# Will this change to a Trainium2 kernel pass its check?

The kernel runs 3 model parts in a row (tinyllama, hgrn, minicpm2) on the 8 cores of one Trainium2 chip. It is written with Tile and Bass and kept as a source tree under src/, which a build step joins into one file. The check builds it, runs it in the instruction-level simulator with the race detector on, and compares the outputs with a reference. The source before the change passes.

## The change

~~~diff
--- a/src/hgrn/ffn_out.py
+++ b/src/hgrn/ffn_out.py
@@ -3,7 +3,7 @@
 from src.hgrn.config import BLOCKS, OWN, T
 def ffn_out(cx, s, i, slot, *free):
     p = s.p
-    w, here = cx.stream.get("wd2")
+    w, here = cx.stream.get("h_wd")
     hid = [p.hid[i][:, T * k : T * k + T] for k in range(BLOCKS)]
     s.parts[i] = yield from send_partial(cx, f"half{i}", p.stage[slot], p.parts[i], groups_of(OWN), hid, [w[:, k, :] for k in range(BLOCKS)], here, s.hid[i], *free)
 def finish(cx, s, i):
--- a/src/hgrn/weights.py
+++ b/src/hgrn/weights.py
@@ -11,7 +11,7 @@
         Load("yu_half", [128, 12, 2 * HALF], []),
         Load("yuf", [128, 12, 3 * OWN], yuf),
         Load("h_wgu", [128, 12, 2 * FF], paired(ins["w_mgate"], 0, FF, OWN) + paired(ins["w_mup"], FF, FF, OWN)),
-        Load("wd2", [128, 4, D], plain(ins["w_mdown"])),
+        Load("h_wd", [128, 4, D], plain(ins["w_mdown"])),
     ]
 def vectors(ins):
     return [("h_" + n, ins[n]) for n in ("g_a", "b_u", "b_f", "g_m")]
--- a/src/schedule.py
+++ b/src/schedule.py
@@ -38,11 +38,14 @@
     tl, hl, ml = t_weights.loads(cx, ti), h_weights.loads(hi), m_weights.loads(mi)
     t.x1all, t.y0T, h.mixed, h.x1all, h.parts, m.seen = {}, {}, {}, {}, {}, {}
     rotary = lambda: t_weights.rotary(cx, t.p)
-    cx.stream = Stream(cx, [*tl[:6], rotary, *tl[6:-1], gate(t.x1all, 1), tl[-1], *hl[:-1], gate(t.y0T, 0), hl[-1], *ml[:2], gate(h.mixed, 1), *ml[2:]])
+    t.mixed = {}
+    order = [*tl[:6], rotary, *tl[6:-3], gate(t.mixed, 0), tl[-3], gate(t.mixed, 1), tl[-2], gate(t.x1all, 0), tl[-1]]
+    order += [gate(t.x1all, 1), *hl[:-2], gate(t.x1all, 2), *hl[-2:], *ml[:2], gate(h.mixed, 1), *ml[2:]]
+    cx.stream = Stream(cx, order)
     t.p = t_plan.plan(cx)
     h.p = h_plan.plan(cx, t.p)
     m.p = m_plan.plan(cx, h.p)
-    for s, names in ((t, "r hT projected turned v qkT p_read pT_read attended mixT mixed x1 x1_turned hid parts down y0 y0all"), (h, "s x1 x1_turned hid y1 y1all")):
+    for s, names in ((t, "r hT projected turned v qkT p_read pT_read attended mixT x1 x1_turned hid parts down y0 y0all"), (h, "s x1 x1_turned hid y1 y1all")):
         for n in names.split():
             setattr(s, n, {})
     t.glu_done, t.next = None, h.p
@@ -120,7 +123,7 @@
     run(ins[2])
     h_out.send_rows(cx, h, 0)
     run(h_out.ffn_out(cx, h, 2, 1, *cx.exchange.ends("half0")))
-    cx.stream.free("wd2", cx.pe.now())
+    cx.stream.free("h_wd", cx.pe.now())
 def decode_attention(cx, h, m):
     keys = m_cache.turn_keys(cx, m)
     for _ in range(5):
--- a/src/tinyllama/ffn_out.py
+++ b/src/tinyllama/ffn_out.py
@@ -5,14 +5,16 @@
 from src.tinyllama.config import HALF, NEXT, REST, T, WHOLE
 def ffn_out(cx, s, i):
     p = s.p
-    w, here = cx.stream.get("wd")
+    w = [cx.stream.get(f"wd{j}") for j in range(3)]
     hid = [p.hid[i][:, T * k : T * k + T] for k in range(WHOLE)] + [p.hid[i][0:HALF, T * WHOLE : T * WHOLE + T]]
-    rows = [w[:, k, :] for k in range(WHOLE)] + [w[0:HALF, WHOLE, :]]
+    rows = [w[k // 2][0][:, k % 2, :] for k in range(WHOLE)] + [w[2][0][0:HALF, 1, :]]
+    here = [mark for _, mark in w]
     slot = (2, 0, 1)[i]
-    s.parts[i] = yield from send_partial(cx, f"part{i}", p.stage[slot], p.parts[i], groups_of(NEXT, REST), hid, rows, here, s.hid[i], s.attended[2], *cx.exchange.ends("mix"))
+    s.parts[i] = yield from send_partial(cx, f"part{i}", p.stage[slot], p.parts[i], groups_of(NEXT, REST), hid, rows, *here, s.hid[i], s.attended[2], *cx.exchange.ends("mix"))
     s.down[i] = cx.pe.now()
     if i == 2:
-        cx.stream.free("wd", s.down[i])
+        for j in range(3):
+            cx.stream.free(f"wd{j}", s.down[i])
 def finish(cx, s, i):
     nc, p = cx.nc, s.p
     bank, m = add_parts(cx, p.parts[i], slice(0, T), s.parts[i])
--- a/src/tinyllama/weights.py
+++ b/src/tinyllama/weights.py
@@ -10,6 +10,8 @@
     qkv = [Load(n, [128, 16, w], [(lambda t: t[:].rearrange("p (g j) n -> p g (j n)", j=STEP), view(n))]) for n, w in (("w_q", QUERY), ("w_k", KEYS), ("w_v", KEYS))]
     gu = [Load(n, [128, 16, FF], _rows_of_x1(ins[n])) for n in ("w_gate", "w_up")]
     down = ins["w_down"][0 : 128 * WHOLE, :].rearrange("(k p) n -> p k n", p=128)
+    wd = [Load(f"wd{j}", [128, 2, D], [(lambda t: t[:], down[:, 2 * j : 2 * j + 2, :])]) for j in range(2)]
+    wd.append(Load("wd2", [128, 2, D], [(lambda t: t[:, 0, :], down[:, 4, :]), (lambda t: t[0:HALF, 1, :], ins["w_down"][128 * WHOLE : FF, :])]))
     return [
         *x,
         *qkv,
@@ -17,7 +19,7 @@
         Pad(5632),
         *gu,
         Load("gu_half", [128, 16, 2 * HALF], []),
-        Load("wd", [128, WHOLE + 1, D], [(lambda t: t[:, 0:WHOLE, :], down), (lambda t: t[0:HALF, WHOLE, :], ins["w_down"][128 * WHOLE : FF, :])]),
+        *wd,
     ]
 def _rows_of_x1(w):
     out = [(lambda t: t[:].rearrange("p (c h) n -> p c h n", h=2)[:, :, 0], w[0:NEXT_D, :].rearrange("(c r) n -> r c n", r=NEXT)[0:128])]
~~~

## Review

The diff splits the tile wd into wd0, wd1 and wd2, renames the later wd2 to h_wd and moves gates in the stream order. Where in src/ are Stream, Load, Pad and gate defined and used?

~~~text
$ grep -rnE 'Stream\(|class Load|class Pad|Pad\(|gate\(|stream\.(get|free|fill|[a-z_]+)' src
src/minicpm2/output.py:7:    w, here = cx.stream.get("wo3")
src/minicpm2/output.py:11:    cx.stream.free("wo3", m)
src/minicpm2/values.py:6:    v, here = cx.stream.get("v3")
src/minicpm2/values.py:28:    cx.stream.free("v3", m)
src/minicpm2/project.py:11:    w, here = cx.stream.get("wqkv3")
src/minicpm2/project.py:18:    cx.stream.free("wqkv3", m)
src/minicpm2/ffn.py:10:    w, here = cx.stream.get("wgu3")
src/minicpm2/ffn.py:19:    cx.stream.free("wgu3", m)
src/minicpm2/ffn.py:31:    w, here = cx.stream.get("wd3")
src/minicpm2/ffn.py:34:    cx.stream.free("wd3", m)
src/minicpm2/cache.py:8:    k, here = cx.stream.get("k3")
src/minicpm2/scores.py:8:    k, _ = cx.stream.get("k3")
src/minicpm2/scores.py:25:    cx.stream.free("k3", m)
src/schedule.py:41:    cx.stream = Stream(cx, [*tl[:6], rotary, *tl[6:-1], gate(t.x1all, 1), tl[-1], *hl[:-1], gate(t.y0T, 0), hl[-1], *ml[:2], gate(h.mixed, 1), *ml[2:]])
src/schedule.py:55:    cx.stream.advance()
src/schedule.py:123:    cx.stream.free("wd2", cx.pe.now())
src/common/stream.py:2:class Load:
src/common/stream.py:11:class Pad:
src/tinyllama/ffn_out.py:8:    w, here = cx.stream.get("wd")
src/tinyllama/ffn_out.py:15:        cx.stream.free("wd", s.down[i])
src/tinyllama/output.py:8:    w, here = cx.stream.get("wo")
src/tinyllama/output.py:12:        cx.stream.free("wo", cx.pe.now())
src/tinyllama/project.py:11:        w, here = cx.stream.get(n)
src/tinyllama/project.py:16:            cx.stream.free(n, m)
src/tinyllama/weights.py:17:        Pad(5632),
src/tinyllama/ffn_in.py:6:    half, room = cx.stream.get("gu_half")
src/tinyllama/ffn_in.py:8:        w, here = cx.stream.get(n)
src/tinyllama/ffn_in.py:13:        half, _ = cx.stream.get("gu_half")
src/tinyllama/ffn_in.py:15:    w, here = cx.stream.get(("w_gate", "w_up")[b % 2])
src/tinyllama/ffn_in.py:42:            cx.stream.free(load, marks[2 * WHOLE])
src/tinyllama/entry.py:7:    x, here = cx.stream.get(f"x{i}")
src/tinyllama/entry.py:21:    cx.stream.free(f"x{i}", m, squared)
src/hgrn/ffn_out.py:6:    w, here = cx.stream.get("wd2")
src/hgrn/gates.py:7:    w, here = cx.stream.get("yuf")
src/hgrn/gates.py:8:    half, room = cx.stream.get("yu_half")
src/hgrn/gates.py:14:    w, here = cx.stream.get("yuf")
src/hgrn/gates.py:15:    half, _ = cx.stream.get("yu_half")
src/hgrn/gates.py:37:        cx.stream.free("yuf", marks[4])
src/hgrn/gates.py:38:        cx.stream.free("yu_half", marks[4])
src/hgrn/output.py:8:    w, here = cx.stream.get("wo2")
(43 lines in all)
~~~

The stream classes sit in src/common/stream.py and the order is built at src/schedule.py:41; the definition of gate was not in the lines shown. How does the stream place a Load in SBUF, wait for old owners, and treat a gate?

~~~text
$ cat -n src/common/stream.py | sed -n '1,80p'
1	from src.common.order import Mark
2	class Load:
3	    def __init__(self, name, shape, pieces):
4	        self.name, self.shape, self.pieces = name, shape, pieces
5	        self.after, self.freed, self.mark, self.tile = [], None, None, None
6	    def bytes(self):
7	        n = 2
8	        for x in self.shape[1:]:
9	            n *= x
10	        return -(-n // 32) * 32
11	class Pad:
12	    def __init__(self, size):
13	        self.size = size
14	class Gate:
15	    def __init__(self, mark):
16	        self.mark = mark
17	class Stream:
18	    SEMS = 14
19	    def __init__(self, cx, loads):
20	        self.cx, self.queue = cx, [x for x in loads if not isinstance(x, Pad)]
21	        self.loads = {x.name: x for x in loads if isinstance(x, Load)}
22	        self.sems = [cx.tc.alloc_semaphore(f"stream{k}") for k in range(self.SEMS)]
23	        self.counts, self.sent = [0] * self.SEMS, 0
24	        size = cx.arena.end["ring"] - cx.arena.start["ring"]
25	        head, live = 0, []
26	        for x in loads:
27	            if isinstance(x, Pad):
28	                head += x.size
29	            if not isinstance(x, Load):
30	                continue
31	            if head + x.bytes() > size:
32	                head = 0
33	            lo, hi = head, head + x.bytes()
34	            x.after = [y for a, b, y in live if a < hi and lo < b]
35	            left = [(a, min(b, lo), y) for a, b, y in live if a < lo] + [(max(a, hi), b, y) for a, b, y in live if b > hi]
36	            live = left + [(lo, hi, x)]
37	            x.tile = cx.arena.tile("ring", x.name, x.shape, at=lo)
38	            head = hi
39	    def advance(self):
40	        cx, nc = self.cx, self.cx.nc
41	        while self.queue and self._may_go(self.queue[0]):
42	            x = self.queue.pop(0)
43	            if isinstance(x, Gate):
44	                cx.hold(nc.sync, x.mark())
45	                continue
46	            if callable(x):
47	                x()
48	                continue
49	            if not x.pieces:
50	                x.mark = [m for y in x.after for m in y.freed]
51	                continue
52	            k = self.sent % self.SEMS
53	            self.sent += 1
54	            if self.counts[k]:
55	                cx.hold(nc.sync, Mark(self.sems[k], self.counts[k]))
56	            for y in x.after:
57	                cx.hold(nc.sync, *y.freed)
58	            for part, source in x.pieces:
59	                source = source(nc.sync) if callable(source) else source
60	                nc.sync.dma_start(out=part(x.tile), in_=source).then_inc(self.sems[k], 16)
61	                self.counts[k] += 16
62	            x.mark = Mark(self.sems[k], self.counts[k])
63	    def _may_go(self, x):
64	        return x.mark() is not None if isinstance(x, Gate) else callable(x) or all(y.freed is not None for y in x.after)
65	    def get(self, name):
66	        self.advance()
67	        x = self.loads[name]
68	        assert x.mark is not None, f"{name} has not been sent for"
69	        return x.tile, x.mark
70	    def free(self, name, *marks):
71	        self.loads[name].freed = marks
72	        self.advance()
~~~

The stream places loads in a ring, wraps to 0 when a load does not fit, waits for the overlapping earlier loads still live there to be freed, and a gate blocks later loads until its mark exists. What are the exact TinyLlama loads and their sizes after the change?

~~~text
$ cat -n src/tinyllama/weights.py | sed -n '1,70p'
1	from concourse import bass
2	from src.common.order import Mark
3	from src.common.rows import plain
4	from src.common.stream import Load, Pad
5	from src.common.types import ALU
6	from src.tinyllama.config import D, FF, HALF, KEYS, NEXT, NEXT_D, OWN, QUERY, REST, STEP, T, TILES, WHOLE
7	def loads(cx, ins):
8	    x = [Load(f"x{i}", [128, D], [(lambda t: t[:], ins["x"][T * i : T * i + T, :])]) for i in range(TILES)]
9	    view = lambda n: ins[n].rearrange("(g p j) n -> p g (j n)", p=128, j=STEP)
10	    qkv = [Load(n, [128, 16, w], [(lambda t: t[:].rearrange("p (g j) n -> p g (j n)", j=STEP), view(n))]) for n, w in (("w_q", QUERY), ("w_k", KEYS), ("w_v", KEYS))]
11	    gu = [Load(n, [128, 16, FF], _rows_of_x1(ins[n])) for n in ("w_gate", "w_up")]
12	    down = ins["w_down"][0 : 128 * WHOLE, :].rearrange("(k p) n -> p k n", p=128)
13	    return [
14	        *x,
15	        *qkv,
16	        Load("wo", [128, 2, D], plain(ins["w_o"])),
17	        Pad(5632),
18	        *gu,
19	        Load("gu_half", [128, 16, 2 * HALF], []),
20	        Load("wd", [128, WHOLE + 1, D], [(lambda t: t[:, 0:WHOLE, :], down), (lambda t: t[0:HALF, WHOLE, :], ins["w_down"][128 * WHOLE : FF, :])]),
21	    ]
22	def _rows_of_x1(w):
23	    out = [(lambda t: t[:].rearrange("p (c h) n -> p c h n", h=2)[:, :, 0], w[0:NEXT_D, :].rearrange("(c r) n -> r c n", r=NEXT)[0:128])]
24	    for c in range(8):
25	        for h, row in enumerate((NEXT * c + 128, NEXT_D + REST * c)):
26	            out.append((lambda t, c=c, h=h: t[64 * h : 64 * h + 64, 2 * c + 1], w[row : row + REST, :]))
27	    return out
28	def gain_pieces(ins):
29	    return [(slice(0, 4), slice(0, 512), ins["g_a"].rearrange("(g n) -> g n", g=4))]
30	def own_pieces(cx, ins):
31	    g = ins["g_m"]
32	    return [
33	        (0, slice(0, 128), lambda e: g[bass.ds(cx.pid(e) * NEXT, 128)]),
34	        (1, slice(0, 64), lambda e: g[bass.ds(cx.pid(e) * NEXT + 128, 64)]),
35	        (1, slice(64, 128), lambda e: g[bass.ds(cx.pid(e) * REST + NEXT_D, 64)]),
36	    ]
37	def own_columns(cx, p):
38	    pool, sem = cx.nc.gpsimd, cx.tc.alloc_semaphore("xown_in")
39	    x, pid = cx.inputs("tinyllama")["x"].rearrange("(i p) n -> p i n", p=T), cx.pid(cx.nc.gpsimd)
40	    pool.dma_start(out=p.xown[:, :, 0:NEXT], in_=x[:, :, bass.ds(pid * NEXT, NEXT)]).then_inc(sem, 16)
41	    pool.dma_start(out=p.xown[:, :, NEXT:OWN], in_=x[:, :, bass.ds(pid * REST + NEXT_D, REST)]).then_inc(sem, 16)
42	    p.xown_in = Mark(sem, 32)
43	def rotary(cx, p):
44	    ins, sem = cx.inputs("tinyllama"), cx.tc.alloc_semaphore("tinyllama_rotary")
45	    for j, n in enumerate(("cos", "sin")):
46	        cx.nc.sync.dma_start(out=p.cs[:, :, j, :], in_=ins[n].rearrange("(i p) e -> p i e", p=128)).then_inc(sem, 16)
47	    p.cs_in = Mark(sem, 32)
48	def shape_rotary(cx, p):
49	    dve = cx.nc.vector
50	    cx.hold(dve, p.cs_in)
51	    for h in range(2):
52	        cx.dve.tick(dve.tensor_copy(p.cos[:, :, 32 * h : 32 * h + 32], p.cs[:, :, 0, :]))
53	        p.ready = cx.dve.tick(dve.tensor_scalar(p.sin[:, :, 32 * h : 32 * h + 32], p.cs[:, :, 1, :], (-1.0, 1.0)[h], None, ALU.mult))
~~~

The second group of loads in the stream order is HGRN's, which the change renames in part. What are the HGRN loads, their shapes and their order?

~~~text
$ cat -n src/hgrn/weights.py | sed -n '1,40p'
1	from src.common.order import Mark
2	from src.common.rows import paired, plain
3	from src.common.stream import Load
4	from src.common.types import ALU
5	from src.hgrn.config import D, FF, HALF, OWN
6	def loads(ins):
7	    yuf = [x for j, n in enumerate(("w_y", "w_u", "w_f")) for x in paired(ins[n], OWN * j, OWN, OWN)]
8	    out = [(lambda t: t[:, 0, :], ins["w_o"][0:128, :]), (lambda t: t[0:HALF, 1, :], ins["w_o"][128:OWN, :])]
9	    return [
10	        Load("wo2", [128, 2, D], out),
11	        Load("yu_half", [128, 12, 2 * HALF], []),
12	        Load("yuf", [128, 12, 3 * OWN], yuf),
13	        Load("h_wgu", [128, 12, 2 * FF], paired(ins["w_mgate"], 0, FF, OWN) + paired(ins["w_mup"], FF, FF, OWN)),
14	        Load("wd2", [128, 4, D], plain(ins["w_mdown"])),
15	    ]
16	def vectors(ins):
17	    return [("h_" + n, ins[n]) for n in ("g_a", "b_u", "b_f", "g_m")]
18	def bias(cx, p):
19	    sem = cx.tc.alloc_semaphore("b_o2_in")
20	    cx.nc.gpsimd.dma_start(out=p.b_o[:], in_=cx.inputs("hgrn")["b_o"][:].partition_broadcast(128)).then_inc(sem, 16)
21	    p.b_o_in = Mark(sem, 16)
22	def forget_bias(cx, s):
23	    cx.hold(cx.nc.vector, s.vectors.ready)
24	    s.b_f = cx.dve.tick(cx.nc.vector.tensor_scalar(s.p.b_f[:], s.vectors.col("h_b_f", 2), 1.5, 0.5, ALU.add, ALU.mult))
~~~

The stream size is taken from the arena region named ring in src/common/stream.py:24. Where are the ring bounds, the gate dictionaries mixed and x1all, and the configuration constants set?

~~~text
$ grep -rnE '"ring"|\.mixed|\.x1all|^[A-Z_, 0-9]+ = ' src
src/minicpm2/config.py:1:N, FIRST = 24, 104
src/minicpm2/config.py:2:D, OWN, HALF = 1536, 192, 64
src/minicpm2/config.py:3:K_TILES = 12
src/minicpm2/config.py:4:E, GROUPS, PAIRS, BLOCKS, PAST = 64, 3, 12, 5, 640
src/minicpm2/config.py:5:ROWS = N * GROUPS
src/minicpm2/config.py:6:QKV = (GROUPS + 2) * E
src/minicpm2/config.py:7:FF, FF_BLOCKS, FF_ROWS = 480, 4, 120
src/minicpm2/config.py:8:SCORE_SCALE, RESIDUAL_SCALE = 0.125, 0.194
src/minicpm2/output.py:18:    s.x1all = cx.exchange.gather("x13", p.xall[1][:], p.xm[1][:], end, stat)
src/minicpm2/ffn.py:12:    joined = join_halves(cx, x[:], N, N, s.x1all)
src/minicpm2/ffn.py:13:    r = gathered_root(cx, p.cols[0:N, 0:3], x[:], 8, D, N, s.x1all)
src/minicpm2/ffn.py:17:        m = cx.pe.tick(chain(cx, bank.f[0:N, 0:FF], [(t, w[:, k, FF * h : FF * h + FF]) for k, t in enumerate(operand(x))], {0: [*free, here, s.x1all], 8: [joined]}))
src/minicpm2/scores.py:5:PARTS = ((0, 512), (512, PAST + 1 - 512))
src/schedule.py:39:    t.x1all, t.y0T, h.mixed, h.x1all, h.parts, m.seen = {}, {}, {}, {}, {}, {}
src/schedule.py:41:    cx.stream = Stream(cx, [*tl[:6], rotary, *tl[6:-1], gate(t.x1all, 1), tl[-1], *hl[:-1], gate(t.y0T, 0), hl[-1], *ml[:2], gate(h.mixed, 1), *ml[2:]])
src/common/arena.py:2:AREAS = {
src/common/arena.py:4:    "ring": 121600,
src/common/stream.py:18:    SEMS = 14
src/common/stream.py:24:        size = cx.arena.end["ring"] - cx.arena.start["ring"]
src/common/stream.py:37:            x.tile = cx.arena.tile("ring", x.name, x.shape, at=lo)
src/common/consts.py:4:MASKED = -(2.0**100)
src/common/exchange.py:4:    ARRIVALS = 16
src/common/types.py:2:F32, BF16, I32, U8 = mybir.dt.float32, mybir.dt.bfloat16, mybir.dt.int32, mybir.dt.uint8
src/common/types.py:3:ACT, ALU, AX = mybir.ActivationFunctionType, mybir.AluOpType, mybir.AxisListType
src/common/types.py:4:EPS = 1e-6
src/common/types.py:5:CORES = 8
src/tinyllama/config.py:1:TOKENS, TILES, T = 384, 3, 128
src/tinyllama/config.py:2:D, OWN, NEXT, REST = 2048, 256, 192, 64
src/tinyllama/config.py:3:NEXT_D = 8 * NEXT
src/tinyllama/config.py:4:HEADS, E = 4, 64
src/tinyllama/config.py:5:QUERY, KEYS = HEADS * E, E
src/tinyllama/config.py:6:QKV = QUERY + 2 * KEYS
src/tinyllama/config.py:7:FF, WHOLE, HALF = 704, 5, 64
src/tinyllama/config.py:8:STEP = 4
src/tinyllama/config.py:9:SCORE_SCALE = 0.125
src/tinyllama/output.py:10:    s.mixed[i] = yield from send_partial(cx, f"mix{i}", p.stage[i % 2], p.mixed[i], groups_of(NEXT, REST), lhs, [w[:, k, :] for k in range(2)], here, s.mixT[i], *cx.exchange.ends(f"mix{i - 2}"))
src/tinyllama/output.py:15:    bank, m = add_parts(cx, p.mixed[i], slice(0, T), s.mixed[i])
src/tinyllama/output.py:25:    s.x1all[i] = cx.exchange.gather(f"x1{i}", p.x1all[i][:], p.x1m[i][:], end, stat)
src/tinyllama/plan.py:27:    p.mixed = [tile("mix", f"mixed{i}", [128, 8, 256]) for i in three]
src/tinyllama/plan.py:28:    p.x1all = [tile("entry", f"x1all{i}", [128, 8, 258]) for i in three]
(59 lines in all)
~~~

src/common/arena.py:4 gives the ring 121600 bytes. The diff and src/tinyllama/config.py:2 give wd0 to wd2 8192 bytes each, together the 24576 of wd; t.mixed[i] comes from send_partial, whose kind of mark is not yet known. Open hazards: mixed and x1all semaphores reused or waited late on sync, a blocked sync queue, ring bytes. How does the exchange use semaphores and engines?

~~~text
$ cat -n src/common/exchange.py | sed -n '1,80p'
1	from src.common.order import Mark
2	from src.common.types import F32, I32
3	class Exchange:
4	    ARRIVALS = 16
5	    def __init__(self, cx):
6	        self.cx, self.sent = cx, []
7	    def gather(self, name, every, mine, *after):
8	        return self._send(name, every, mine, after, repeat="R p f -> S p R f")
9	    def scatter(self, name, every, mine, *after):
10	        return self._send(name, every, mine, after, rearrange="R p (S f) -> S p R f")
11	    def _send(self, name, every, mine, after, **pattern):
12	        cx, pool = self.cx, self.cx.nc.gpsimd
13	        arrived, done = (cx.tc.alloc_semaphore(f"{name}_{end}") for end in ("in", "out"))
14	        cx.hold(pool, *after)
15	        pool.remote_dma_broadcast_einops(every.bitcast(I32), mine.bitcast(I32), remote_sem=arrived, local_sem=done, **pattern)
16	        end = Mark(done, pool.remote_dma_broadcast_local_sem_inc)
17	        self.sent.append((name, end))
18	        return Mark(arrived, self.ARRIVALS)
19	    def open(self):
20	        cx, t = self.cx, self.cx.consts.minus_half
21	        every = cx.arena.tile("const", "hello", [128, 8, 1], F32)
22	        self.opened = self.gather("hello", every[:], t[:], cx.consts.half_ready)
23	    def ends(self, *kinds):
24	        return [end for name, end in self.sent if name.startswith(kinds)]
25	    def finish(self):
26	        self.cx.hold(self.cx.nc.gpsimd, self.opened, *self.ends(""))
~~~

src/common/exchange.py allocates an arrival semaphore for each send and returns a mark of 16 on it. The grep on mixed named src/tinyllama/output.py:10 as the writer of t.mixed through send_partial. Where are send_partial and add_parts defined?

~~~text
$ grep -rnE 'def |nc\.sync|\.sync\b' src/common
src/common/norm.py:2:def squares(cx, junk, x, out, *after):
src/common/norm.py:6:def inverse_root(cx, out, mean, ss, width, *after):
src/common/norm.py:12:def gathered_root(cx, cols, every, slots, width, n, *after):
src/common/norm.py:19:def row(cx, out, scale, *after):
src/common/reduce.py:2:def groups_of(own, rest=0):
src/common/reduce.py:7:def send_partial(cx, name, stage, every, groups, lhs, weights, *after):
src/common/reduce.py:27:def add_parts(cx, every, rows, arrived):
src/common/arena.py:13:    def __init__(self, arena, tensor):
src/common/arena.py:15:    def __getitem__(self, key):
src/common/arena.py:22:    def __init__(self, banks):
src/common/arena.py:24:    def take(self):
src/common/arena.py:26:    def give(self, bank, *marks):
src/common/arena.py:29:    def __init__(self, nc, stack):
src/common/arena.py:40:    def tile(self, area, name, shape, dtype=BF16, at=None):
src/common/arena.py:47:    def reuse(self, area, at=0):
src/common/arena.py:49:def _product(xs):
src/common/stream.py:3:    def __init__(self, name, shape, pieces):
src/common/stream.py:6:    def bytes(self):
src/common/stream.py:12:    def __init__(self, size):
src/common/stream.py:15:    def __init__(self, mark):
src/common/stream.py:19:    def __init__(self, cx, loads):
src/common/stream.py:39:    def advance(self):
src/common/stream.py:44:                cx.hold(nc.sync, x.mark())
src/common/stream.py:55:                cx.hold(nc.sync, Mark(self.sems[k], self.counts[k]))
src/common/stream.py:57:                cx.hold(nc.sync, *y.freed)
src/common/stream.py:59:                source = source(nc.sync) if callable(source) else source
src/common/stream.py:60:                nc.sync.dma_start(out=part(x.tile), in_=source).then_inc(self.sems[k], 16)
src/common/stream.py:63:    def _may_go(self, x):
src/common/stream.py:65:    def get(self, name):
src/common/stream.py:70:    def free(self, name, *marks):
src/common/order.py:4:    def __init__(self, cx, name):
src/common/order.py:6:    def tick(self, inst):
src/common/order.py:10:    def now(self):
src/common/order.py:13:    def __init__(self, cx):
src/common/order.py:15:    def __call__(self, engine, *marks):
src/common/order.py:23:def run(*stages):
src/common/order.py:27:def step(*stages):
src/common/order.py:30:def pause(gaps):
src/common/order.py:33:def weave(main, *others):
src/common/rows.py:1:def plain(w, cols=None, p=128):
(75 lines in all)
~~~

The list of definitions placed send_partial and add_parts in src/common/reduce.py:7 and 27. On which instruction do the here marks and the weights' waits land, and what does send_partial return?

~~~text
$ cat -n src/common/reduce.py | sed -n '1,45p'
1	from src.common.types import ACT
2	def groups_of(own, rest=0):
3	    out = [(slice(2 * own * j, 2 * own * (j + 1)), lambda t, j=j: t[:, 2 * j : 2 * j + 2, 0:own], own) for j in range(4)]
4	    if rest:
5	        out.append((slice(8 * own, 8 * (own + rest)), lambda t: t[:, :, own : own + rest], rest))
6	    return out
7	def send_partial(cx, name, stage, every, groups, lhs, weights, *after):
8	    nc, pe, ends = cx.nc, cx.nc.tensor, []
9	    for j, (cols, part, shape) in enumerate(groups):
10	        bank, free = cx.arena.wide.take()
11	        cx.hold(pe, *free, *after)
12	        width = cols.stop - cols.start
13	        for k, (lhsT, w) in enumerate(zip(lhs, weights)):
14	            inst = pe.matmul(bank.f[:, 0:width], lhsT, w[:, cols], start=k == 0, stop=k == len(lhs) - 1)
15	        m = cx.pe.tick(inst)
16	        src = bank.f[:, 0:width].rearrange("p (c n) -> p c n", n=shape)
17	        if j % 2:
18	            cx.hold(nc.vector, m, *after)
19	            end = cx.dve.tick(nc.vector.tensor_copy(part(stage), src))
20	        else:
21	            cx.hold(nc.scalar, m, *after)
22	            end = cx.act.tick(nc.scalar.activation(part(stage), src, ACT.Copy))
23	        cx.arena.wide.give(bank, end)
24	        ends.append(end)
25	        yield
26	    return cx.exchange.scatter(name, every[:], stage[:].rearrange("p c n -> p (c n)"), *ends)
27	def add_parts(cx, every, rows, arrived):
28	    pe, n = cx.nc.tensor, every.shape[2]
29	    bank, free = cx.arena.wide.take()
30	    cx.hold(pe, *free, arrived, cx.consts.ready)
31	    for c in range(8):
32	        inst = pe.matmul(bank.f[0 : rows.stop - rows.start, 0:n], cx.consts.eye[:, rows], every[:, c, :], start=c == 0, stop=c == 7)
33	    return bank, cx.pe.tick(inst)
~~~

send_partial returns a scatter arrival mark. Open: without the y0T gate h_wd depends on w_gate being freed correctly. Does src/tinyllama/ffn_in.py:42 free w_gate after its last reader?

~~~text
$ cat -n src/tinyllama/ffn_in.py | sed -n '1,60p'
1	from src.common.glu import glu_columns
2	from src.common.norm import gathered_root, row
3	from src.common.pipes import chain
4	from src.tinyllama.config import D, FF, HALF, T, WHOLE
5	def join_columns(cx, s):
6	    half, room = cx.stream.get("gu_half")
7	    for j, n in enumerate(("w_gate", "w_up")):
8	        w, here = cx.stream.get(n)
9	        cx.hold_pool(here, *room)
10	        s.half = cx.pool.tick(cx.nc.gpsimd.tensor_copy(half[:, :, HALF * j : HALF * j + HALF], w[:, :, 128 * WHOLE : FF]))
11	def _block(cx, s, b):
12	    if b == 2 * WHOLE:
13	        half, _ = cx.stream.get("gu_half")
14	        return (lambda k: half[:, k, :]), s.half
15	    w, here = cx.stream.get(("w_gate", "w_up")[b % 2])
16	    c = 128 * (b // 2)
17	    return (lambda k: w[:, k, c : c + 128]), here
18	def ffn_in(cx, s, i):
19	    nc, p = cx.nc, s.p
20	    x, arrived = p.x1all[i], s.x1all[i]
21	    cols = p.cols[:, 24 + 3 * (i % 2) : 27 + 3 * (i % 2)]
22	    r = gathered_root(cx, cols, x[:], 8, D, 128, arrived)
23	    x_tiles = [x[:, k // 2, T * (k % 2) : T * (k % 2) + T] for k in range(16)]
24	    g, u, rest = (cx.arena.wide.take() for _ in range(3))
25	    marks = {}
26	    for b in range(2 * WHOLE + 1):
27	        block, here = _block(cx, s, b)
28	        (bank, free), at = ((g, u)[b % 2], b // 2) if b < 8 else (rest, b - 8)
29	        waits = [*free, here, arrived]
30	        marks[b] = cx.pe.tick(chain(cx, bank.f[:, T * at : T * at + T], [(block(k), x_tiles[k]) for k in range(16)], {0: waits}))
31	        if b == 1:
32	            line = row(cx, p.row[i][:], cols[:, 2:3], r)
33	        if b == 7:
34	            blocks = lambda v: v.rearrange("p (b t) -> p b t", t=T)
35	            read, s.glu_done = glu_columns(cx, p.glu, blocks(p.hid[i][:, 0:512]), blocks(g[0].f), blocks(u[0].f), p.row[i][:], 4, 128, marks[7], line, s.glu_done)
36	            cx.arena.wide.give(g[0], read)
37	            cx.arena.wide.give(u[0], read)
38	        if b < 2 * WHOLE:
39	            yield
40	    if i == 2:
41	        for load in ("w_gate", "w_up", "gu_half"):
42	            cx.stream.free(load, marks[2 * WHOLE])
43	    f, hid, one = rest[0].f, p.hid[i], lambda v: v.unsqueeze(1)
44	    glu_columns(cx, p.glu, one(hid[:, 512:640]), one(f[:, 0:128]), one(f[:, 128:256]), p.row[i][:], 1, 128, marks[10], line, s.glu_done)
45	    read, s.glu_done = glu_columns(cx, p.glu, one(hid[0:64, 640:768]), one(f[0:64, 256:384]), one(f[64:128, 256:384]), p.row[i][:], 1, 64, cx.dve.now())
46	    cx.arena.wide.give(rest[0], read)
47	    s.hid[i] = s.glu_done
~~~

marks[2 * WHOLE] at src/tinyllama/ffn_in.py:42 follows all the PE blocks. Two more DMA loads shift the 14 semaphores of src/common/stream.py:18 by two places from the HGRN loads on, so semaphores are reused earlier: x0 and x1 own stream semaphores 0 and 1, which the change hands to h_wgu and h_wd. Which engines wait for x0 and x1, and do the marks passed to free at src/tinyllama/entry.py:21 cover them?

~~~text
$ cat -n src/tinyllama/entry.py | sed -n '1,40p'
1	from src.common.norm import inverse_root, squares
2	from src.common.pipes import turn
3	from src.common.types import ALU
4	from src.tinyllama.config import D, STEP
5	def entry(cx, s, i):
6	    nc, p = cx.nc, s.p
7	    x, here = cx.stream.get(f"x{i}")
8	    s.hT[i] = []
9	    for half in range(2):
10	        k0 = 8 * half
11	        cols = [512 * (k // STEP) + k % STEP for k in range(k0, k0 + 8)]
12	        bank, m = turn(cx, [(lambda h, k=k: h[:, 128 * k : 128 * k + 128], x[:, c : c + 512 - STEP + 1 : STEP]) for k, c in enumerate(cols)], here)
13	        gain = s.gains.cols[:, k0 : k0 + 8].unsqueeze(2).to_broadcast([128, 8, 128])
14	        cx.hold(nc.vector, m, s.gains.ready)
15	        end = cx.dve.tick(nc.vector.tensor_tensor(p.hT[i][:, k0 : k0 + 8, :], bank.h.rearrange("p (k t) -> p k t", t=128), gain, ALU.mult))
16	        cx.arena.small.give(bank, end)
17	        s.hT[i].append(end)
18	    ss, mean, r = (p.cols[:, 3 * i + j : 3 * i + j + 1] for j in range(3))
19	    squared = squares(cx, p.wide_junk[:], x[:], ss, here)
20	    s.r[i] = inverse_root(cx, r, mean, ss, D, squared)
21	    cx.stream.free(f"x{i}", m, squared)
~~~

x0 to x2 are freed with both waiters' marks. Which engine does squares, which waits for x0 to x2, use and mark?

~~~text
$ cat -n src/common/norm.py | sed -n '1,30p'
1	from src.common.types import ACT, ALU, AX, EPS, F32
2	def squares(cx, junk, x, out, *after):
3	    cx.hold(cx.nc.scalar, cx.squared, *after)
4	    cx.squared = cx.act.tick(cx.nc.scalar.activation(junk, x, ACT.Square, accum_out=out))
5	    return cx.squared
6	def inverse_root(cx, out, mean, ss, width, *after):
7	    nc, n = cx.nc, out.shape[0]
8	    cx.hold(nc.vector, *after)
9	    m = cx.dve.tick(nc.vector.tensor_scalar(mean, ss, 1.0 / width, EPS, ALU.mult, ALU.add))
10	    cx.hold_pool(m, cx.consts.ready)
11	    return cx.pool.tick(nc.gpsimd.tensor_tensor(out, mean, cx.consts.minus_half[0:n], ALU.pow))
12	def gathered_root(cx, cols, every, slots, width, n, *after):
13	    nc = cx.nc
14	    pitch = every.shape[2] // 2
15	    parts = every[0:n].rearrange("p c f -> p (c f)").bitcast(F32).rearrange("p (c f) -> p f c", f=pitch)[:, pitch - 1, 0:slots]
16	    cx.hold(nc.vector, *after)
17	    m = cx.dve.tick(nc.vector.tensor_reduce(cols[:, 0:1], parts, AX.X, ALU.add))
18	    return inverse_root(cx, cols[:, 2:3], cols[:, 1:2], cols[:, 0:1], width, m)
19	def row(cx, out, scale, *after):
20	    nc = cx.nc
21	    bank, free = cx.arena.small.take()
22	    cx.hold(nc.tensor, *free, cx.consts.ready, *after)
23	    m = cx.pe.tick(nc.tensor.matmul(bank.f[:, 0:128], scale.to_broadcast([128, 128]), cx.consts.eye32[:], start=True, stop=True))
24	    cx.hold(nc.scalar, m)
25	    end = cx.act.tick(nc.scalar.activation(out, bank.f[:, 0:128], ACT.Copy))
26	    cx.arena.small.give(bank, end)
27	    return end
~~~

Turn got the x mark at src/tinyllama/entry.py:12. On which engine do turn and chain hold their waits and tick?

~~~text
$ grep -rnE 'def |hold|tick|return' src/common/pipes.py
2:def warm(cx, count, rhs, *after):
4:    cx.hold(cx.nc.tensor, *free, *after)
7:    cx.arena.wide.give(bank, cx.pe.tick(inst))
8:def chain(cx, out, pairs, waits=None):
12:            cx.hold(pe, *waits[k])
14:    return inst
15:def turn(cx, blocks, *after):
18:    cx.hold(pe, *free, cx.consts.ready, *after)
23:    return bank, cx.pe.tick(inst)
24:def turn_out(cx, x, width, out, gains, *after):
28:    cx.hold(nc.scalar, mark)
31:        end = cx.act.tick(inst)
33:    return end
~~~

src/common/norm.py:3 and src/common/pipes.py:18 show that x loads are waited for on ACT and PE. The question left for the check is whether the whole changed kernel builds, runs clean and matches the reference.

## Verdict

1. Change: wd becomes three loads of 8192 bytes, HGRN's wd2 becomes h_wd, gates on t.mixed and x1all 0 and 2 enter, and the y0T gate leaves.
2. Bytes: 3 * 8192 = 24576, the size of wd, so later offsets stay. h_wgu covers 13824 to 38400 and h_wd 38400 to 50688. stream.py:34 and 56 make h_wd wait for w_gate, freed by PE's last block (ffn_in.py:42), which also follows the Pool copy through s.half.
3. Reads: send_partial holds all three wd marks; row indices k // 2 and k % 2 match the pieces loaded, and the unwritten quarter of wd2 (partitions 64 to 127 of index 1) is not read.
4. Gates: mixed comes from scatter, x1all from gather, each with its own semaphore and 16 arrivals. Their sends stand on Pool and need only loads ahead of the gates on sync, so no cycle appears. t.mixed is no longer reset.
5. Semaphores (weighs most): 16 DMA loads precede MiniCPM2's, so h_wgu and h_wd reuse those of x0 and x1. The ACT and PE waiters are covered by free(m, squared), held by sync for yuf.

Forecast: passes.

## The check

~~~text
tile_stack_tinyllama_hgrn_minicpm2.py: 44 modules, 1466 lines
Relative error of output 0 in the simulator: 4.346e-03
Relative error of output 1 in the simulator: 6.054e-03
Relative error of output 2 in the simulator: 5.971e-03
1 passed
~~~

## What the pass rests on

The changed kernel passed with relative errors of 4.346e-03, 6.054e-03 and 5.971e-03. Without the y0T gate, h_wd is kept off w_gate's bytes by the mark that src/tinyllama/ffn_in.py:42 hands to free. Where does the library raise RaceCondition, and where does it report a read as potentially conflicting?

~~~text
$ grep -rnE 'RaceCondition|potentially conflicting' lib/concourse
(library or docs, not printed)
~~~

The grep pointed to lib/concourse/race_detector.pyi:41 and 42 for RaceCondition and SemaphoreRace and printed no line for the read message. The question for this run is whether an early free mark on w_gate alone, with w_up and gu_half left as they were, makes the kernel fail, and with which message.

With the y0T gate gone, sync sends h_wd into bytes 38400 to 50688, where w_gate lies, as soon as PE reaches the mark passed to free at src/tinyllama/ffn_in.py:42. That mark, marks[2 * WHOLE] of tile 2, follows the last read of w_gate. If w_gate is freed with marks[0] instead, sync waits just for the first block, and h_wd's DMA is unordered with PE's reads in blocks 2, 4, 6 and 8 of tile 2. The race detector should likely report a data race.

~~~diff
--- a/src/tinyllama/ffn_in.py
+++ b/src/tinyllama/ffn_in.py
@@ -39,7 +39,7 @@
             yield
     if i == 2:
         for load in ("w_gate", "w_up", "gu_half"):
-            cx.stream.free(load, marks[2 * WHOLE])
+            cx.stream.free(load, marks[0 if load == "w_gate" else 2 * WHOLE])
     f, hid, one = rest[0].f, p.hid[i], lambda v: v.unsqueeze(1)
     glu_columns(cx, p.glu, one(hid[:, 512:640]), one(f[:, 0:128]), one(f[:, 128:256]), p.row[i][:], 1, 128, marks[10], line, s.glu_done)
     read, s.glu_done = glu_columns(cx, p.glu, one(hid[0:64, 640:768]), one(f[0:64, 256:384]), one(f[64:128, 256:384]), p.row[i][:], 1, 64, cx.dve.now())
~~~

The build should succeed; the run likely stops with RaceCondition between h_wd's DMA write on sync and a PE read of w_gate, or else with a potentially conflicting read of w_gate.

~~~text
tile_stack_tinyllama_hgrn_minicpm2.py: 44 modules, 1466 lines
E   concourse.bass_interp.WorkerRaceCondition: Worker process crashed during simulation: 1 (exit code 1), 2 (exit code 1), 3 (exit code 1), 4 (exit code 1), 5 (exit code 1), 6 (exit code 1), 7 (exit code 1), 8 (exit code 1)
E   Worker 1 raised bass_rust.RaceCondition: Single-core race (core 0)
E   WRITE(timed_kernel/h_wd_123) without proper synchronization with prior op READ(timed_kernel/w_gate_113) which is PE instruction #743, but this WRITE is only synchronized with PE instructions through #725. The current op is SDMA packets on HWDGE queue of SP (qSPDynamicHW) engines 0,1,2,3,4,5,6,7,8,9,10,11,12,13,14,15 (#64 on engine 0).
E   Prior Instruction I-1615 :  PE Matmult out=[dt.float32@bank7_set+128:[[512, 128], [1, 128]]] in=[dt.bfloat16@timed_kernel/x1all2_174_set:[[2064, 128], [1, 128]], dt.bfloat16@timed_kernel/w_gate_113_set+128:[[11264, 128], [1, 128]]] start_tensor_calc=True stop_tensor_calc=False tile_size=(128, 128) tile_position=(0, 0)  layer=timed_kernel
E   Current Instruction I-1771 :  SP DMACopy wait:S[pe]>=104 out=[dt.bfloat16@timed_kernel/h_wd_123_set:[[6144, 128], [1536, 4], [1, 1536]]] in=[dt.bfloat16@hgrn_w_mdown_set:[[1536, 128], [196608, 4], [1, 1536]]] queue=qSPDynamicHW mode=Copy oob_is_err=True cce_op=AluOpType.bypass single_packet=False ant_dge_precooked=True  update:S[stream1]+=16 layer=timed_kernel
E   Prior READ AP: PhysicalAccessPattern(ap=[[11264, 128], [1, 128]], offset=128, dtype=dt.bfloat16, dynamic_ap_info=None, memref='timed_kernel/w_gate_113', memsetref='timed_kernel/w_gate_113_set', shape_register=None, bass_ap=None)
E   Current WRITE AP: PhysicalAccessPattern(ap=[[6144, 128], [1536, 4], [1, 1536]], offset=0, dtype=dt.bfloat16, dynamic_ap_info=None, memref='timed_kernel/h_wd_123', memsetref='timed_kernel/h_wd_123_set', shape_register=None, bass_ap=None)
E   Shadow view of prior READ:621
E   Shadow view of current WRITE:941
E   Prior Instruction Traceback:
E     File "test_sim_stack_tinyllama_hgrn_minicpm2.py", line 1161, in test_tile_stack_tinyllama_hgrn_minicpm2
E       _rtest()
E     File "test_sim_stack_tinyllama_hgrn_minicpm2.py", line 867, in test_tile_stack_tinyllama_hgrn_minicpm2
E       _ret = tile_stack_tinyllama_hgrn_minicpm2_kernel(tc, ins, outs)
E     File "src/main.py:6, in tile_stack_tinyllama_hgrn_minicpm2_kernel
E       schedule__build(tc, ins, outs)
E     File "src/schedule.py:17, in schedule__build
E       schedule__prompt(cx, t, h, m)
E     File "src/schedule.py:94, in schedule__prompt
E       common_order__run(ins[2])
E     File "src/common/order.py:25, in common_order__run
E       for _ in s:
E     File "src/tinyllama/ffn_in.py:30, in tinyllama_ffn_in__ffn_in
E       marks[b] = cx.pe.tick(common_pipes__chain(cx, bank.f[:, tinyllama_config__T * at : tinyllama_config__T * at + tinyllama_config__T], [(block(k), x_tiles[k]) for k in range(16)], {0: waits}))
E     File "src/common/pipes.py:13, in common_pipes__chain
E       inst = pe.matmul(out, lhsT, rhs, start=k == 0, stop=k == last)
E   Current Instruction Traceback:
E     File "test_sim_stack_tinyllama_hgrn_minicpm2.py", line 1161, in test_tile_stack_tinyllama_hgrn_minicpm2
E       _rtest()
E     File "test_sim_stack_tinyllama_hgrn_minicpm2.py", line 867, in test_tile_stack_tinyllama_hgrn_minicpm2
E       _ret = tile_stack_tinyllama_hgrn_minicpm2_kernel(tc, ins, outs)
E     File "src/main.py:6, in tile_stack_tinyllama_hgrn_minicpm2_kernel
E       schedule__build(tc, ins, outs)
E     File "src/schedule.py:17, in schedule__build
E       schedule__prompt(cx, t, h, m)
E     File "src/schedule.py:94, in schedule__prompt
E       common_order__run(ins[2])
E     File "src/common/order.py:25, in common_order__run
E       for _ in s:
E     File "src/tinyllama/ffn_in.py:42, in tinyllama_ffn_in__ffn_in
...
E     File "src/common/stream.py:60, in advance
E       nc.sync.dma_start(out=part(x.tile), in_=source).then_inc(self.sems[k], 16)
E   caused by RuntimeError: in instruction I-1771: OpDebugInfo(OpDebugInfoData { op_name: None, tensorizer_id: None, filename: Some("tile_stack_tinyllama_hgrn_minicpm2.py"), lineno: Some(290), bass_funcname: Some("common_stream__Stream.advance"), kernel_name: Some("test_tile_stack_tinyllama_hgrn_minicpm2:timed_kernel"), 
E   (The other workers' errors are in this exception's `raised`, and on stderr.)
1 failed
~~~

## Why

In src/common/stream.py, sync holds on the freed marks of the earlier loads whose ring bytes a new load takes. h_wd takes bytes of w_gate, which src/tinyllama/ffn_in.py:42 frees with marks[2 * WHOLE], the PE mark of tile 2's final block. With that mark the changed kernel, without the t.y0T gate, passed. With marks[0] for w_gate instead, the run stopped with RaceCondition: h_wd's DMA waited for pe >= 104 and was ordered with PE through #725, while PE #743 read w_gate. The runs do not isolate the wd split, the new gates, the semaphore reuse, or whether the y0T gate would have hidden the early mark. To carry away: HGRN's w_mdown load passed when w_gate's free mark followed tile 2's final block, and raced in the changed kernel when it followed the first.

Read before the verdict: src/common/stream.py:1-80, src/tinyllama/weights.py:1-70, src/hgrn/weights.py:1-40, src/common/exchange.py:1-80, src/common/reduce.py:1-45, src/tinyllama/ffn_in.py:1-60, src/tinyllama/entry.py:1-40, src/common/norm.py:1-30.
